# Will this change to a Trainium2 kernel pass its check?

The kernel runs 3 model parts in a row (gte, moonl, ernie) on the 8 cores of one Trainium2 chip. It is written with Tile and Bass and kept as a source tree under src/, which a build step joins into one file. The check builds it, runs it in the instruction-level simulator with the race detector on, and compares the outputs with a reference. The source before the change passes.

## The change

~~~diff
--- a/src/schedule.py
+++ b/src/schedule.py
@@ -29,13 +29,12 @@
 from src.moonl import rows as m_rows
 def loads(k):
     s, gate = k.s, stream.gate
-    values = e_loads.values(k)
-    items = g_loads.own(k) + g_loads.up_w(k) + g_loads.down_w(k) + m_loads.queries(k)
-    items += [gate(s.s_mix, 2 * SENT)] + m_loads.latent(k)
-    items += [gate(s.s_x1, 3 * SENT)] + m_loads.out_w(k) + m_loads.gate_up_w(k)
-    items += [gate(s.s_part, 3 * SENT), gate(s.dn, 4)] + e_loads.keys(k)
-    items += [gate(s.s_lat, 4 * SENT)] + m_loads.down_w(k) + e_loads.small(k) + e_loads.gate_w(k)
-    items += [gate(s.s_mmix, SENT)] + values
+    items = g_loads.own(k) + g_loads.up_w(k) + g_loads.down_w(k) + m_loads.queries(k) + m_loads.latent(k)
+    items += [gate(s.s_mix, 2 * SENT)] + m_loads.out_w(k)
+    items += [gate(s.s_x1, 3 * SENT)] + m_loads.gate_up_w(k) + m_loads.down_w(k)
+    items += [gate(s.s_part, 3 * SENT), gate(s.dn, 4)] + e_loads.keys(k) + e_loads.gate_w(k)
+    items += [gate(s.s_lat, 4 * SENT)] + e_loads.small(k)
+    items += [gate(s.vp, 4)] + e_loads.values(k)
     items += [gate(s.s_h2, 3 * SENT)] + e_loads.queries(k)
     items += [gate(s.kev_a, 8), gate(s.kev_d, 9)] + e_loads.out_w(k)
     items += [gate(s.s_mpart, 3 * SENT), gate(s.s_y, SENT)] + e_loads.up_w(k)
~~~

## Review

The diff reorders the load list in src/schedule.py: several loads move to earlier places among the gates and e_loads.values loses the s_mmix gate for a gate on s.vp at 4. How does the rest of src/schedule.py use these loads, and on which engines do they run?

~~~text
$ cat -n src/schedule.py | sed -n '1,80p'
1	from types import SimpleNamespace
2	from src.common import arena, attention, consts, params, sems, stream
3	from src.common import exchange, warm
4	from src.common.exchange import FIRST_GOT, SENT
5	from src.ernie import attn as e_attn
6	from src.ernie import keys as e_keys
7	from src.ernie import loads as e_loads
8	from src.ernie import mlp as e_mlp
9	from src.ernie import oproj as e_oproj
10	from src.ernie import plan as e_plan
11	from src.ernie import qkv as e_qkv
12	from src.gte import attn as g_attn
13	from src.gte import loads as g_loads
14	from src.gte import mlp as g_mlp
15	from src.gte import oproj as g_oproj
16	from src.gte import plan as g_plan
17	from src.gte import qkv as g_qkv
18	from src.gte import rows as g_rows
19	from src.gte import turn as g_turn
20	from src.moonl import attn as m_attn
21	from src.moonl import inp as m_inp
22	from src.moonl import lift as m_lift
23	from src.moonl import loads as m_loads
24	from src.moonl import mlp as m_mlp
25	from src.moonl import oproj as m_oproj
26	from src.moonl import plan as m_plan
27	from src.moonl import proj as m_proj
28	from src.moonl import reorder as m_reorder
29	from src.moonl import rows as m_rows
30	def loads(k):
31	    s, gate = k.s, stream.gate
32	    values = e_loads.values(k)
33	    items = g_loads.own(k) + g_loads.up_w(k) + g_loads.down_w(k) + m_loads.queries(k)
34	    items += [gate(s.s_mix, 2 * SENT)] + m_loads.latent(k)
35	    items += [gate(s.s_x1, 3 * SENT)] + m_loads.out_w(k) + m_loads.gate_up_w(k)
36	    items += [gate(s.s_part, 3 * SENT), gate(s.dn, 4)] + e_loads.keys(k)
37	    items += [gate(s.s_lat, 4 * SENT)] + m_loads.down_w(k) + e_loads.small(k) + e_loads.gate_w(k)
38	    items += [gate(s.s_mmix, SENT)] + values
39	    items += [gate(s.s_h2, 3 * SENT)] + e_loads.queries(k)
40	    items += [gate(s.kev_a, 8), gate(s.kev_d, 9)] + e_loads.out_w(k)
41	    items += [gate(s.s_mpart, 3 * SENT), gate(s.s_y, SENT)] + e_loads.up_w(k)
42	    return items
43	def sp(k):
44	    nc, s = k.nc, k.s
45	    first = g_loads.inputs(k) + g_loads.out_w(k) + g_loads.gate_w(k)
46	    stream.issue(k, first, window=sems.RING)
47	    k.pid = nc.sync.partition_id()
48	    rest = loads(k)
49	    k.at = stream.places(first + rest)
50	    stream.issue(k, rest, len(first))
51	    for arrived, n, done in ((s.l0, 2, s.done0), (s.l1, 4, s.done1)):
52	        nc.sync.wait_ge(s.rw, n)
53	        nc.sync.wait_ge(arrived, FIRST_GOT)
54	        nc.sync.nop().then_inc(done, 1)
55	def pool(k):
56	    nc, s = k.nc, k.s
57	    consts.pool(k)
58	    g_qkv.pool_fill(k)
59	    g_qkv.pool(k, k.g.wkh, k.g.wk, "wk")
60	    g_turn.pool(k)
61	    g_qkv.pool(k, k.g.wqh, k.g.wq, "wq")
62	    exchange.hello(k)
63	    consts.pool_loads(k)
64	    attention.pool(k, k.ga)
65	    g_attn.pool(k)
66	    g_oproj.pool(k)
67	    m_reorder.pool(k)
68	    g_mlp.pool(k)
69	    m_inp.pool(k)
70	    m_proj.pool(k)
71	    m_lift.pool(k)
72	    g_rows.pool(k)
73	    attention.pool(k, k.ma)
74	    e_mlp.clear(k)
75	    m_attn.pool(k)
76	    m_oproj.pool(k)
77	    m_mlp.pool(k)
78	    m_rows.pool(k)
79	    e_oproj.pool(k)
80	    e_mlp.pool(k)
~~~

The SP engine issues the loads in list order through stream.issue, and stream.places gives k.at. The gate on s.vp at 4 is new in the diff. Where are vp, the other gated semaphores and SENT set, incremented and waited on in src/?

~~~text
$ grep -rnE '\bvp\b|\bdn\b|s_lat\b|s_mmix\b|s_mix\b|s_x1\b|SENT =|GOT =' src
src/gte/mlp.py:37:    dve.wait_ge(s.dn, 4)
src/gte/attn.py:47:        exchange.to_all(k, k.g.recv[24 * part : 24 + 16 * part], k.g.mix[64 * part : 64 * part + 64, 0:x], k.s.xa, k.s.s_mix, "rearrange",
src/gte/qkv.py:42:        last.then_inc(s.vp, 1)
src/gte/qkv.py:53:        act.wait_ge(s.vp, i + 1)
src/gte/oproj.py:54:    exchange.to_die(k, [(x, g.x1T[:, x], g.x1T[:, 0], s.xx1) for x in range(1, 4)], s.s_x1)
src/moonl/proj.py:67:    for sem, sends in ((s.s_mix, 2), (s.s_x1, 3), (s.s_part, 3)):
src/moonl/proj.py:70:    exchange.to_all(k, m.krA[64:96], m.krT[64:96, :], s.xk, s.s_lat, "repeat", "R p f -> S p R f")
src/moonl/proj.py:72:    exchange.to_all(k, m.latA[:].rearrange("p r t n -> p r (t n)"), m.latT[:].rearrange("p t n -> p (t n)"), s.xl, s.s_lat, "repeat", "R p f -> S p R f")
src/moonl/proj.py:74:    exchange.to_all(k, m.qA[0:64], m.qn[:], s.xn, s.s_lat, "rearrange", "R (h d) S n -> S d R (h n)", h=2)
src/moonl/proj.py:76:    exchange.to_all(k, m.qA[64:96], m.qr[:].rearrange("p x h n -> p x (h n)"), s.xr, s.s_lat, "rearrange", "R (S d) x c -> S (x d) R c", d=16)
src/moonl/mlp.py:29:    dve.wait_ge(s.dn, 8)
src/moonl/attn.py:46:    k.nc.gpsimd.wait_ge(k.s.s_lat, 4 * SENT)
src/moonl/attn.py:48:    exchange.to_all(k, m.mixR[:], m.mix[:], k.s.xm, k.s.s_mmix, "rearrange", "R (S i) b n -> S (b i) R n", i=16)
src/moonl/lift.py:20:    last.then_inc(s.vp, 1)
src/moonl/lift.py:37:    dve.wait_ge(s.vp, 4)
src/schedule.py:34:    items += [gate(s.s_mix, 2 * SENT)] + m_loads.latent(k)
src/schedule.py:35:    items += [gate(s.s_x1, 3 * SENT)] + m_loads.out_w(k) + m_loads.gate_up_w(k)
src/schedule.py:36:    items += [gate(s.s_part, 3 * SENT), gate(s.dn, 4)] + e_loads.keys(k)
src/schedule.py:37:    items += [gate(s.s_lat, 4 * SENT)] + m_loads.down_w(k) + e_loads.small(k) + e_loads.gate_w(k)
src/schedule.py:38:    items += [gate(s.s_mmix, SENT)] + values
src/common/mlp.py:44:    last.then_inc(s.dn, 1)
src/common/mlp.py:48:        act.wait_ge(s.dn, d0 + x)
src/common/exchange.py:3:SENT = 16
src/common/exchange.py:5:FIRST_GOT = sum(FIRST_BITS.values())
src/common/exchange.py:6:GOT = 16
src/common/sems.py:5:    "qk", "raw", "rp", "vp", "vv",
src/common/sems.py:8:    "mtd", "op", "gt", "up", "ga", "hd", "dn", "pt", "su",
src/common/sems.py:13:    "s_mix", "s_x1", "s_part", "s_lat", "s_mmix", "s_h2", "s_mpart", "s_y",
~~~

The grep showed vp incremented at src/gte/qkv.py:42 and src/moonl/lift.py:20, and s_mmix sent to at src/moonl/attn.py:48, two lines after a gpsimd wait on s_lat at line 46. What does src/moonl/attn.py do around lines 46 to 48?

~~~text
$ cat -n src/moonl/attn.py | sed -n '1,60p'
1	from types import SimpleNamespace
2	from src.common import attention, exchange
3	from src.common.exchange import SENT
4	from src.moonl.config import BLOCKS, SCALE
5	def describe(k):
6	    nc, m = k.nc, k.m
7	    def bank_m(n):
8	        return k.bank.f32(n % 4, 128 * (n % 4 + 1))
9	    def bank_t(h, b):
10	        return k.bank.f32(4 + b % 2, 512 - 128 * b)
11	    def scores(n):
12	        h, b = divmod(n, 4)
13	        keys = 128 * (b + 1)
14	        nc.tensor.matmul(bank_m(n), m.mq[:, h, 128 * b : keys], m.mk[:, h, 0:keys], start=True, stop=False)
15	        return nc.tensor.matmul(bank_m(n)[:, 128 * b :], k.c.id[:], k.c.mask[:], start=False, stop=True)
16	    def scores_t(h, b):
17	        st = bank_t(h, b)
18	        nc.tensor.matmul(st, m.mk[:, h, 128 * b : 128 * b + 128], m.mq[:, h, 128 * b :], start=True, stop=False)
19	        nc.tensor.matmul(st[:, 0:128], k.c.mask[:], k.c.id[:], start=False, stop=False)
20	        diag = m.mdiag[:, 4 * h + b : 4 * h + 4].rearrange("p n q -> p (n q)")
21	        return nc.tensor.matmul(st, k.c.ones[:], diag, start=False, stop=True)
22	    def bank_v(h):
23	        return k.bank.f32(6 + h, 260).rearrange("p (b d) -> p b d", d=65)
24	    def weights(h, b):
25	        n = 512 - 128 * b
26	        return [(m.mpT[:, h, b, :n], slice(0, n))]
27	    def values(h, b):
28	        for qb in range(b, BLOCKS):
29	            last = nc.tensor.matmul(bank_v(h)[:, qb], m.mpT[:, h, b, 128 * (qb - b) : 128 * (qb - b) + 128], m.mv[:, b, h, :], start=b == 0 and qb == 0, stop=b == BLOCKS - 1)
30	        return last
31	    def normal(h):
32	        return m.mix[:, :, 64 * h : 64 * h + 64], bank_v(h)[:, :, 0:64], bank_v(h)[:, :, 64], m.mrc[:, h]
33	    return SimpleNamespace(tiles=((0, 1, 2, 3), (4, 5, 6, 7)), t=4, slots=4, m0=8, t0=15, h0=3, scores=scores, scores_t=scores_t, values=values, bank_m=bank_m, bank_t=bank_t,
34	                           weights=weights, scale=SCALE, mx=m.mmx, diag=m.mdiag, normal=normal)
35	def pe(k, a):
36	    pe, s = k.nc.tensor, k.s
37	    pe.wait_ge(s.ke, 2)
38	    pe.wait_ge(s.ko, 2)
39	    pe.wait_ge(s.qo_d, 1)
40	    pe.wait_ge(s.qo_a, 1)
41	    pe.wait_ge(s.vv, 4)
42	    pe.wait_ge(s.ones, 5)
43	    attention.pe(k, a)
44	def pool(k):
45	    m = k.m
46	    k.nc.gpsimd.wait_ge(k.s.s_lat, 4 * SENT)
47	    k.nc.gpsimd.wait_ge(k.s.nm, 5)
48	    exchange.to_all(k, m.mixR[:], m.mix[:], k.s.xm, k.s.s_mmix, "rearrange", "R (S i) b n -> S (b i) R n", i=16)
~~~

The grep showed SENT in src/common/exchange.py, and the exchange.to_all calls from which s_mmix, s_lat and s_mix are raised. Which count and which queue stand behind the s_mmix and s_lat gates?

~~~text
$ cat -n src/common/exchange.py | sed -n '1,70p'
1	from concourse.replica_groups import PhysicalAddress, get_dma_mask_from_physical, get_hbm_peer, logical_to_physical_core_id
2	ARMS = 128
3	SENT = 16
4	FIRST_BITS = {1: 16, 2: 16, 3: 16, 4: 8, 5: 8, 6: 8, 7: 8}
5	FIRST_GOT = sum(FIRST_BITS.values())
6	GOT = 16
7	def to_all(k, dst, src, arrived, sent, kind, pattern, **sizes):
8	    k.nc.gpsimd.remote_dma_broadcast_einops(dst, src, remote_sem=arrived, local_sem=sent, sizes=sizes or None, **{kind: pattern})
9	def hello(k):
10	    k.nc.gpsimd.wait_ge(k.s.ones, 2)
11	    to_all(k, k.c.hello[:], k.c.zero[0:16, 0:16], k.s.hi, k.s.sent, "repeat", "R p f -> S p R f")
12	def to_partner(k, dst, src, arrived, sent):
13	    for arm in k.nc.gpsimd.switch_core_id(n=ARMS):
14	        peer = get_hbm_peer(arm.pa)
15	        k.nc.gpsimd.remote_dma(dst, src, remote_sem=arrived, local_sem=sent, pid=peer.peer_pid, routing_id=peer.peer_routing_id,
16	                               dma_engine_mask=peer.peer_dma_mask)
17	def to_die(k, moves, sent):
18	    for arm in k.nc.gpsimd.switch_core_id(n=ARMS):
19	        for x, dst, src, arrived in moves:
20	            peer = PhysicalAddress.from_phys(logical_to_physical_core_id(arm.logical ^ x))
21	            mask = get_dma_mask_from_physical(arm.pa.phys, peer.phys)
22	            assert mask == 0xFFFF, (arm.logical, x, mask)
23	            k.nc.gpsimd.remote_dma(dst, src, remote_sem=arrived, local_sem=sent, pid=peer.pnc, routing_id=peer.rid, dma_engine_mask=mask)
24	def route_to_first(arm):
25	    first = PhysicalAddress.from_phys(logical_to_physical_core_id(arm.logical - arm.logical % 8))
26	    return first, get_dma_mask_from_physical(arm.pa.phys, first.phys)
27	def to_first(k, slots, src, arrived):
28	    for arm in k.nc.gpsimd.switch_core_id(n=ARMS):
29	        r = arm.logical % 8
30	        if r:
31	            first, mask = route_to_first(arm)
32	            assert mask.bit_count() == FIRST_BITS[r], (arm.logical, mask)
33	            k.nc.gpsimd.remote_dma(slots[r], src, remote_sem=arrived, local_sem=k.s.sent, pid=first.pnc, routing_id=first.rid, dma_engine_mask=mask)
34	            k.nc.gpsimd.sem_inc(arrived, FIRST_GOT)
35	        if r == 0 or FIRST_BITS[r] < SENT:
36	            k.nc.gpsimd.sem_inc(k.s.sent, SENT - FIRST_BITS.get(r, 0))
~~~

s_mmix rises by 16 when the send of m.mix at src/moonl/attn.py:48 is done, and gpsimd waits there for s_lat at 64 first. The new gate needs vp 4, raised in src/moonl/lift.py:20. When in lift is vp raised, and what must arrive or load before it?

~~~text
$ cat -n src/moonl/lift.py | sed -n '1,60p'
1	from src.common.exchange import GOT
2	from src.common.stream import landed
3	def blocks(ap):
4	    return ap.rearrange("p (b r i) -> p b r i", b=4, r=8)
5	def from_cores(ap):
6	    return ap.rearrange("p r (b i) -> p b r i", b=4)
7	def pe(k):
8	    pe, m, s = k.nc.tensor, k.m, k.s
9	    landed(k, pe, "mlift")
10	    pe.wait_ge(s.lp, 2)
11	    for h in range(2):
12	        for t in range(2):
13	            last = pe.matmul(k.bank.f32(h, 512, rows=(0, 64)), m.lift[:, t, h, 0:64], m.latP[:, t, :], start=t == 0, stop=t == 1)
14	        last.then_inc(s.kn, 1)
15	    pe.wait_ge(s.qx, 1)
16	    for b in range(4):
17	        for t in range(2):
18	            last = pe.matmul(k.bank.f32(2, 512)[:, 128 * b : 128 * b + 128].rearrange("p (h e) -> p h e", h=2), m.latP[:, t, b * 128 : b * 128 + 128],
19	                             m.lift[:, t, :, 64:128], start=t == 0, stop=t == 1)
20	    last.then_inc(s.vp, 1)
21	def act(k):
22	    act, m, s = k.nc.scalar, k.m, k.s
23	    for h in range(2):
24	        act.wait_ge(s.kn, h + 1)
25	        act.copy(m.mk[0:64, h, :], k.bank.f32(h, 512, rows=(0, 64))).then_inc(s.ke, 1)
26	    act.wait_ge(s.xn, GOT)
27	    act.wait_ge(s.xr, GOT)
28	    act.copy(blocks(m.mq[0:96, 1]), from_cores(m.qA[:, :, 64:128])).then_inc(s.qo_a, 1)
29	def dve(k):
30	    dve, m, s = k.nc.vector, k.m, k.s
31	    dve.wait_ge(s.xl, GOT)
32	    for t in range(2):
33	        dve.tensor_copy(blocks(m.latP[:, t]), from_cores(m.latA[:, :, t])).then_inc(s.lp, 1)
34	    dve.wait_ge(s.xn, GOT)
35	    dve.wait_ge(s.xr, GOT)
36	    dve.tensor_copy(blocks(m.mq[0:96, 0]), from_cores(m.qA[:, :, 0:64])).then_inc(s.qo_d, 1)
37	    dve.wait_ge(s.vp, 4)
38	    dve.tensor_copy(m.mv[:, :, :, 0:64], k.bank.f32(2, 512).rearrange("p (b h e) -> p b h e", b=4, h=2)).then_inc(s.vv, 1)
39	def pool(k):
40	    pool, m, s = k.nc.gpsimd, k.m, k.s
41	    pool.memset(m.mv[:, :, :, 64:65], 1.0).then_inc(s.ones, 1)
42	    pool.wait_ge(s.ones, 3)
43	    for t in (m.mq, m.mk):
44	        pool.memset(t[96:128], 0.0).then_inc(s.ones, 1)
45	    pool.wait_ge(s.ones, 5)
46	    pool.wait_ge(s.xk, GOT)
47	    for h in range(2):
48	        pool.tensor_copy(blocks(m.mk[64:96, h]), from_cores(m.krA[64:96])).then_inc(s.ko, 1)
~~~

The lift lines belong to the vp gate; the loaded tiles themselves come from e_loads and m_loads in the diff. Which tiles do the load lists of src/ernie/loads.py fill?

~~~text
$ grep -rnE . src/ernie/loads.py
1:from concourse import bass
2:from src.common.stream import by_row, load, pieces
3:def cache(k, name, dst, source):
4:    half = k.pid % 2
5:    src = k.ins[source][:, :, :, :].rearrange("(i c x) h (p t) d -> c x h i p t d", c=4, x=2, p=128)[bass.ds(k.pid // 2, 1)].squeeze(0)
6:    return [load(name, dst[:, 3 * j + i], src[bass.ds(core, 1), bass.ds(half, 1), i].squeeze(0).squeeze(0))
7:            for j, core in enumerate((half, 1 - half)) for i in range(3)]
8:def keys(k):
9:    return cache(k, "kc", k.e.kc, "ernie_k_past")
10:def values(k):
11:    return cache(k, "vc", k.e.vc, "ernie_v_past")
12:def small(k):
13:    e = k.e
14:    return pieces("ewk", e.ewk[:], by_row(k, "ernie_w_k"), 8) + pieces("ewv", e.ewv[:], by_row(k, "ernie_w_v"), 8) + pieces("ewd", e.ewd[:], by_row(k, "ernie_w_down"), 3)
15:def queries(k):
16:    return pieces("ewq", k.e.ewq[:], by_row(k, "ernie_w_q"), 2)
17:def out_w(k):
18:    return pieces("ewo", k.e.ewo[:], by_row(k, "ernie_w_o"), 2)
19:def gate_w(k):
20:    return pieces("ewg", k.e.ewg[:], by_row(k, "ernie_w_gate"), 4)
21:def up_w(k):
22:    return pieces("ewu", k.e.ewu[:], by_row(k, "ernie_w_up"), 4)
~~~

vp reaches its last count at src/moonl/lift.py:20 after the matmul on bank 2, mlift landed and lp at 2; e_loads fills e.vc, e.kc, e.ewk, e.ewv, e.ewd and e.ewg. Where in src/ do these tiles get their addresses?

~~~text
$ grep -rnE '(place|plan|arena|at)\(|\bvc\b|\bkc\b|ewk|ewg|ewd' src/ernie/plan.py
6:KEYS = stack(W0, W1, ("kc", (P, 6, 11, 128), BF), ("ewg", (P, 8, 384), BF))
7:CACHE = stack(W3, W3 + 34 * KB, ("kT", (P, 66, 128), BF), ("vc", (P, 6, 11, 128), BF))
9:SMALL = stack(W2 + 22 * KB + 512, W3, ("ewk", (P, 8, 128), BF), ("ewv", (P, 8, 128), BF), ("ewd", (P, 3, 1024), BF))
~~~

src/ernie/plan.py:6-9 places kc and ewg in W0 to W1, vc behind kT in W3, and ewk, ewv, ewd at W2 plus 22 KB plus 512. Which tiles of the other plans share these windows?

~~~text
$ grep -rnE 'stack\(|^ *W[0-9]\b.*=|^W[0-9]|BASE|^ +\("[a-zA-Z0-9]+", \(|^(KB|P|TOP|LIMIT)\b' src
src/gte/plan.py:3:KEEP = stack(LAND, LAND + 16 * KB, ("land0", (80, 8, 768), BF), ("recv", (40, 8, 192), BF))
src/gte/plan.py:4:MLP = stack(W0, W1, ("wg", (P, 6, 768), BF), ("wu", (P, 6, 768), BF), ("wd", (P, 6, 768), BF))
src/gte/plan.py:5:WO = stack(W1, W2, ("woA", (P, 4, 768), BF), ("woB", (P, 2, 768), BF))
src/gte/plan.py:6:IN = stack(
src/gte/plan.py:8:    ("x", (P, 5, 768), BF), ("cs", (P, 2, 5, 32), BF), ("cs4", (P, 5, 2, 128), BF), ("wq", (P, 6, 192), BF), ("wk", (P, 6, 192), BF), ("wv", (P, 6, 192), BF),
src/gte/plan.py:9:    ("wqh", (P, 6, 2, 128), BF), ("wkh", (P, 6, 2, 128), BF), ("bv", (1, 192), BF), ("xT", (P, 6, 640), BF),
src/gte/plan.py:11:ATT = stack(
src/gte/plan.py:13:    ("mix", (P, 3, 192), BF), ("cosT", (P, 640), BF), ("sinT", (P, 640), BF), ("raw", (P, 3, 2, 320), BF), ("q", (P, 2, 320), BF), ("qm", (P, 640), BF), ("kk", (P, 2, 640), BF), ("t", (P, 2, 2, 320), BF),
src/gte/plan.py:14:    ("v", (P, 5, 3, 65), BF), ("pT", (P, 2, 5, 384), BF), ("diag", (P, 8, 128), BF), ("mx", (P, 8), F32), ("rc", (P, 2, 3), F32),
src/gte/plan.py:16:OWN = stack(ACTS_END - 3 * KB, ACTS_END, ("xo", (80, 768), BF), ("xoT", (P, 6, 80), BF))
src/gte/plan.py:17:ACT = stack(
src/gte/plan.py:19:    ("y0T", (P, 6, 80), BF), ("rows", (80, 768), BF), ("zb", (P, 6, 80), BF), ("z", (P, 6, 80), F32), ("c", (P, 6, 80), F32), ("xg", (P, 6, 80), F32), ("sq", (P, 6, 80), BF),
src/gte/plan.py:20:    ("rs", (P, 80), F32), ("x1", (P, 6, 80), F32), ("x1T", (P, 4, 6, 80), BF), ("act", (P, 2, 320), F32), ("hid", (P, 6, 320), BF), ("part", (P, 3, 480), BF),
src/gte/plan.py:21:    ("psum", (P, 3, 480), BF), ("u", (P, 480), F32), ("mT", (P, 6, 80), BF),
src/ernie/plan.py:5:KEEP = {**stack(LATER, LATER + 2 * KB, ("h2R", (24, 1024), BF)), **stack(LATER + 2 * KB, LATER + 5 * KB, ("parts", (P, 8, 192), BF)), **stack(LATER + 5 * KB, LATER + 6 * KB, ("x2A", (P, 8, 24), F32))}
src/ernie/plan.py:6:KEYS = stack(W0, W1, ("kc", (P, 6, 11, 128), BF), ("ewg", (P, 8, 384), BF))
src/ernie/plan.py:7:CACHE = stack(W3, W3 + 34 * KB, ("kT", (P, 66, 128), BF), ("vc", (P, 6, 11, 128), BF))
src/ernie/plan.py:8:PROJ = stack(W3 + 34 * KB, END, ("ewq", (P, 8, 1024), BF))
src/ernie/plan.py:9:SMALL = stack(W2 + 22 * KB + 512, W3, ("ewk", (P, 8, 128), BF), ("ewv", (P, 8, 128), BF), ("ewd", (P, 3, 1024), BF))
src/ernie/plan.py:10:OUT = stack(W0, W0 + 17 * KB, ("ewo", (P, 8, 1024), BF))
src/ernie/plan.py:11:MLP = stack(W2, W3, ("ewu", (P, 8, 384), BF))
src/ernie/plan.py:12:PARTNER = stack(moonl.BASE, moonl.ACT["x2"][0], ("x6", (P, 2, 8, 3), BF), ("xoR", (P, 8, 3), F32))
src/ernie/plan.py:13:ACTS = stack(
src/ernie/plan.py:15:    ("esq", (P, 2, 8, 3), BF), ("exg", (P, 2, 8, 3), F32), ("ers", (P, 6), F32), ("eh6", (P, 2, 8, 3), BF), ("qk", (P, 10, 6), F32), ("et", (P, 9, 6), F32), ("eq6", (P, 9, 6), BF),
src/ernie/plan.py:16:    ("m1", (P, 48), F32), ("m2", (P, 48), F32), ("m3", (48, 1), F32), ("dg", (48, 48), BF), ("pT", (P, 11, 48), BF), ("pn", (P, 48), F32), ("pvn", (P, 48), F32), ("tot", (P, 48), F32),
src/ernie/plan.py:17:    ("emix", (P, 48), BF), ("xoS", (P, 8, 3), F32), ("ex2", (P, 8, 3), F32), ("esq2", (P, 8, 3), BF), ("exg2", (P, 8, 3), F32), ("ers2", (P, 3), F32), ("eh2", (P, 8, 3), BF), ("h2A", (P, 8, 24), BF),
src/ernie/plan.py:18:    ("eact", (P, 72), F32), ("ehid", (P, 3, 24), BF), ("epart", (P, 192), BF), ("yT", (P, 8, 24), BF),
src/ernie/plan.py:20:ROWS = {**stack(moonl.ACT["mhid"][0], moonl.ACT["mpart"][0], ("erows", (24, 1024), BF)), **stack(moonl.ACT["mact"][0] + 2 * KB, moonl.ACT["mhid"][0], ("hrow", (3, 1024), BF))}
src/moonl/plan.py:3:KEEP = stack(LAND + 16 * KB, LAND_END, ("land1", (64, 8, 1024), BF), ("latA", (P, 8, 2, 64), BF), ("krA", (96, 8, 64), BF), ("qA", (96, 8, 128), BF))
src/moonl/plan.py:4:MLP = {**stack(W1, W2, ("mwd", (P, 6, 1024), BF)), **stack(W2, W3, ("mwg", (P, 8, 704), BF), ("mwu", (P, 8, 704), BF))}
src/moonl/plan.py:5:OUT = stack(W3 + 34 * KB, END, ("mwo", (P, 8, 1024), BF))
src/moonl/plan.py:6:IN = stack(W3, W3 + 34 * KB, ("wq9", (P, 9, 12, 128), BF), ("wkv", (P, 8, 288), BF), ("lift", (P, 2, 2, 128), BF), ("tab", (64, 2, 16), BF), ("tab8", (64, 2, 8, 16), BF))
src/moonl/plan.py:7:BASE = ACTS + 1920 + 960 + 1536
src/moonl/plan.py:8:ATT = stack(
src/moonl/plan.py:9:    BASE, ACTS_END,
src/moonl/plan.py:10:    ("msq", (P, 6, 64), BF), ("mxg", (P, 8, 64), F32), ("mrs", (P, 64), F32), ("h", (P, 8, 64), BF), ("csT", (P, 2, 64), BF), ("qn", (P, 8, 64), BF), ("qr", (P, 2, 2, 64), BF),
src/moonl/plan.py:11:    ("mt", (P, 4, 2, 64), F32), ("kt", (64, 4, 16), F32), ("ss", (64, 1), F32), ("junk", (64, 256), BF), ("lat", (64, 256), BF), ("kr", (64, 32), BF), ("latT", (P, 2, 64), BF),
src/moonl/plan.py:12:    ("krT", (96, 64), BF), ("latP", (P, 2, 512), BF), ("mq", (P, 2, 512), BF), ("mk", (P, 2, 512), BF), ("mv", (P, 4, 2, 65), BF), ("mpT", (P, 2, 4, 512), BF),
src/moonl/plan.py:13:    ("mdiag", (P, 8, 128), BF), ("mmx", (P, 8), F32), ("mrc", (P, 2, 4), F32), ("mix", (P, 4, 128), BF),
src/moonl/plan.py:15:ACT = stack(
(50 lines in all)
~~~

The plan lines show the moonl IN stack at W3 (wq9, wkv, lift, tab, tab8), which vc overlaps, mwd at W1 over woA and woB, and mwo at W3 plus 34 KB. Open hazards: latent lost the s_mix gate, mwo went from s_x1 to s_mix, mwd from s_lat to s_x1, vc from s_mmix to vp. Which gte tiles lie at those addresses?

~~~text
$ cat -n src/gte/plan.py | sed -n '1,30p'
1	from src.common.arena import ACTS, ACTS_END, KB, LAND, W0, W1, W2, W3, stack
2	from src.common.isa import BF, F32, P
3	KEEP = stack(LAND, LAND + 16 * KB, ("land0", (80, 8, 768), BF), ("recv", (40, 8, 192), BF))
4	MLP = stack(W0, W1, ("wg", (P, 6, 768), BF), ("wu", (P, 6, 768), BF), ("wd", (P, 6, 768), BF))
5	WO = stack(W1, W2, ("woA", (P, 4, 768), BF), ("woB", (P, 2, 768), BF))
6	IN = stack(
7	    W2, W3,
8	    ("x", (P, 5, 768), BF), ("cs", (P, 2, 5, 32), BF), ("cs4", (P, 5, 2, 128), BF), ("wq", (P, 6, 192), BF), ("wk", (P, 6, 192), BF), ("wv", (P, 6, 192), BF),
9	    ("wqh", (P, 6, 2, 128), BF), ("wkh", (P, 6, 2, 128), BF), ("bv", (1, 192), BF), ("xT", (P, 6, 640), BF),
10	)
11	ATT = stack(
12	    ACTS, ACTS_END,
13	    ("mix", (P, 3, 192), BF), ("cosT", (P, 640), BF), ("sinT", (P, 640), BF), ("raw", (P, 3, 2, 320), BF), ("q", (P, 2, 320), BF), ("qm", (P, 640), BF), ("kk", (P, 2, 640), BF), ("t", (P, 2, 2, 320), BF),
14	    ("v", (P, 5, 3, 65), BF), ("pT", (P, 2, 5, 384), BF), ("diag", (P, 8, 128), BF), ("mx", (P, 8), F32), ("rc", (P, 2, 3), F32),
15	)
16	OWN = stack(ACTS_END - 3 * KB, ACTS_END, ("xo", (80, 768), BF), ("xoT", (P, 6, 80), BF))
17	ACT = stack(
18	    ACTS + 1920, ACTS_END - 3 * KB,
19	    ("y0T", (P, 6, 80), BF), ("rows", (80, 768), BF), ("zb", (P, 6, 80), BF), ("z", (P, 6, 80), F32), ("c", (P, 6, 80), F32), ("xg", (P, 6, 80), F32), ("sq", (P, 6, 80), BF),
20	    ("rs", (P, 80), F32), ("x1", (P, 6, 80), F32), ("x1T", (P, 4, 6, 80), BF), ("act", (P, 2, 320), F32), ("hid", (P, 6, 320), BF), ("part", (P, 3, 480), BF),
21	    ("psum", (P, 3, 480), BF), ("u", (P, 480), F32), ("mT", (P, 6, 80), BF),
22	)
23	PLAN = {**KEEP, **MLP, **WO, **IN, **ATT, **OWN, **ACT}
~~~

src/gte/plan.py puts no tile at or above W3; woA and woB in W1 face mwd, still behind s_x1. How do stream.issue and stream.places assign semaphores in the new order: can a landed wait be met by another load's increments, and what does issue wait for?

~~~text
$ cat -n src/common/stream.py | sed -n '1,75p'
1	from src.common.sems import RING
2	WINDOW = 6
3	def load(name, dst, src):
4	    return (name, dst, src)
5	def gate(sem, count):
6	    return (None, sem, count)
7	def places(items):
8	    at = {}
9	    for i, (name, _, _) in enumerate(x for x in items if x[0]):
10	        at.setdefault(name, []).append(i)
11	    return at
12	def issue(k, items, i=0, window=WINDOW):
13	    sp, ring = k.nc.sync, k.s.ring
14	    for name, a, b in items:
15	        if name is None:
16	            sp.wait_ge(a, b)
17	            continue
18	        for j in (i - RING, i - window):
19	            if j >= 0 and (j == i - window or window < RING):
20	                sp.wait_ge(ring[j % RING], 16 * (j // RING + 1))
21	        sp.dma_start(a, b).then_inc(ring[i % RING], 16)
22	        i += 1
23	def landed(k, engine, name):
24	    for i in k.at[name][-RING:]:
25	        engine.wait_ge(k.s.ring[i % RING], 16 * (i // RING + 1))
26	def pieces(name, dst, src, tiles):
27	    n = dst.shape[1]
28	    return [load(name, dst[:, t : min(t + tiles, n)], src[:, t : min(t + tiles, n)]) for t in range(0, n, tiles)]
29	def by_row(k, name):
30	    return k.ins[name][:, :].rearrange("(t p) n -> p t n", p=128)
~~~

src/common/stream.py:18-20 makes load i of the rest list wait for load i minus RING and load i minus 6 (the first list, issued with window=sems.RING, waits for load i minus RING), so ring counts stay ordered. The earlier grep over src gives s_mmix one waiter, the gate the diff deletes; m.mix may now be overwritten while src/moonl/attn.py:48 still reads it. Which moonl or ernie tiles lie over m.mix, and who waits on later landed loads, xm or s_h2?

~~~text
$ grep -rnE '^    (BASE|ACTS|LATER|moonl\.|[A-Z]+_?[A-Z]*,|[A-Z]+ \+ ).*,$|\("(mixR|mpart|x2|mhid|mact|mm|ex6|x6)", \(|landed\(k, [a-z_]+, "(e|m|kc|vc)|s\.xm\b|s_h2|^    ACTS|m\.mix\b' src
src/gte/plan.py:12:    ACTS, ACTS_END,
src/gte/plan.py:18:    ACTS + 1920, ACTS_END - 3 * KB,
src/ernie/attn.py:28:    landed(k, pe, "vc")
src/ernie/plan.py:12:PARTNER = stack(moonl.BASE, moonl.ACT["x2"][0], ("x6", (P, 2, 8, 3), BF), ("xoR", (P, 8, 3), F32))
src/ernie/plan.py:14:    moonl.ACT["x2"][0], moonl.ACT["mact"][0],
src/ernie/oproj.py:11:    landed(k, pe, "ewo")
src/ernie/keys.py:7:    landed(k, pe, "kc")
src/moonl/proj.py:9:    landed(k, pe, "mwkv")
src/moonl/attn.py:32:        return m.mix[:, :, 64 * h : 64 * h + 64], bank_v(h)[:, :, 0:64], bank_v(h)[:, :, 64], m.mrc[:, h]
src/moonl/attn.py:48:    exchange.to_all(k, m.mixR[:], m.mix[:], k.s.xm, k.s.s_mmix, "rearrange", "R (S i) b n -> S (b i) R n", i=16)
src/moonl/reorder.py:4:    landed(k, pool, "mwq")
src/moonl/plan.py:9:    BASE, ACTS_END,
src/moonl/plan.py:16:    BASE, ACTS_END,
src/moonl/plan.py:17:    ("mixR", (64, 8, 128), BF), ("x2", (P, 8, 64), F32), ("xg2", (P, 8, 64), F32), ("rs2", (P, 64), F32), ("h2", (P, 4, 8, 64), BF),
src/moonl/plan.py:18:    ("mact", (P, 2, 512), F32), ("mhid", (P, 6, 256), BF), ("mpart", (P, 3, 512), BF), ("mrecv", (P, 3, 512), BF), ("y1T", (P, 8, 64), BF),
src/moonl/lift.py:9:    landed(k, pe, "mlift")
src/moonl/inp.py:33:    landed(k, pool, "mtab")
src/moonl/oproj.py:12:    landed(k, pe, "mwo")
src/moonl/oproj.py:16:    pe.wait_ge(s.xm, GOT)
src/moonl/oproj.py:45:    exchange.to_die(k, [(x, k.m.h2[:, x], k.m.h2[:, 0], k.s.xx2) for x in range(1, 4)], k.s.s_h2)
src/schedule.py:39:    items += [gate(s.s_h2, 3 * SENT)] + e_loads.queries(k)
src/common/consts.py:10:    CONST, CONST_END,
src/common/sems.py:13:    "s_mix", "s_x1", "s_part", "s_lat", "s_mmix", "s_h2", "s_mpart", "s_y",
~~~

src/moonl/plan.py:17-18 lays mixR to y1T from BASE, and by these sizes y1T ends before m.mix; any following line is not shown. Pool lines 76-80 of src/schedule.py follow the m.mix send, which line 75 makes. Which later lines wait for sent counters, clear or drain semaphores at the kernel's end, and what else lies over m.mix?

~~~text
$ grep -rnE 'sends|s\.sent\b|wait_ge\(.*SENT|clear|drain|barrier|^    (nc|k\.nc)\.|^(ACTS|LATER|LAND|W0|W1|W2|W3|END)\b.*=|^ACTS|^    \("([^exwvpcm]|m[^1aitdx])|s_mmix|for (sem|s) in' src
src/gte/turn.py:60:    nc.vector.wait_ge(s.boot, 16)
src/gte/turn.py:61:    nc.vector.tensor_copy(c.id[:], c.id_f[:]).then_inc(s.boot, 1)
src/gte/turn.py:67:    nc.vector.wait_ge(s.csp, 1)
src/gte/turn.py:68:    nc.vector.tensor_copy(c.qkb[:], k.bank.bf(4, 4)).then_inc(s.par, 1)
src/gte/turn.py:77:    k.nc.scalar.wait_ge(k.s.own, 1)
src/gte/turn.py:78:    k.nc.scalar.copy(k.g.xoT[:].rearrange("p t n -> p (t n)"), k.bank.bf(1, 480)).then_inc(k.s.own, 1)
src/gte/turn.py:83:    nc.gpsimd.tensor_copy(rows(0), spread(g.cs[:, 0], 2, 4)).then_inc(s.cs4, 1)
src/gte/turn.py:85:    nc.gpsimd.tensor_copy(rows(1)[:, :, 0:2], spread(g.cs[:, 1], 2, 2)).then_inc(s.cs4, 1)
src/gte/turn.py:86:    nc.gpsimd.tensor_scalar(rows(1)[:, :, 2:4], spread(g.cs[:, 1], 2, 2), -1.0, None, op0=ALU.mult).then_inc(s.cs4, 1)
src/gte/attn.py:39:    k.nc.tensor.wait_ge(k.s.rp, 15)
src/gte/attn.py:40:    k.nc.tensor.wait_ge(k.s.vv, 3)
src/gte/attn.py:41:    k.nc.tensor.wait_ge(k.s.ones, 2)
src/gte/attn.py:44:    k.nc.gpsimd.wait_ge(k.s.hi, GOT)
src/gte/attn.py:45:    k.nc.gpsimd.wait_ge(k.s.nm, 3)
src/gte/rows.py:15:    k.nc.gpsimd.wait_ge(k.s.rw, 1)
src/gte/plan.py:19:    ("y0T", (P, 6, 80), BF), ("rows", (80, 768), BF), ("zb", (P, 6, 80), BF), ("z", (P, 6, 80), F32), ("c", (P, 6, 80), F32), ("xg", (P, 6, 80), F32), ("sq", (P, 6, 80), BF),
src/gte/plan.py:20:    ("rs", (P, 80), F32), ("x1", (P, 6, 80), F32), ("x1T", (P, 4, 6, 80), BF), ("act", (P, 2, 320), F32), ("hid", (P, 6, 320), BF), ("part", (P, 3, 480), BF),
src/gte/qkv.py:88:    k.nc.gpsimd.memset(g.diag[:, 7, :], 0.0)
src/gte/qkv.py:89:    k.nc.gpsimd.memset(g.pT[:, :, :, 320:384], 1.0)
src/gte/qkv.py:90:    k.nc.gpsimd.memset(g.v[:, :, :, 64:65], 1.0).then_inc(k.s.ones, 1)
src/gte/oproj.py:35:    k.nc.scalar.wait_ge(k.s.mtd, 1)
src/gte/oproj.py:53:    k.nc.gpsimd.wait_ge(s.no, 1)
src/ernie/mlp.py:37:def clear(k):
src/ernie/mlp.py:38:    k.nc.gpsimd.wait_ge(k.s.ko, 2)
src/ernie/mlp.py:39:    k.nc.gpsimd.wait_ge(k.s.qo_d, 1)
src/ernie/mlp.py:40:    k.nc.gpsimd.wait_ge(k.s.qo_a, 1)
src/ernie/mlp.py:41:    k.nc.gpsimd.memset(k.e.x2A[:, 1:8, :], 0.0).then_inc(k.s.ones, 1)
src/ernie/mlp.py:42:    k.nc.gpsimd.memset(k.e.parts[:, 1:8, :], 0.0).then_inc(k.s.ones, 1)
src/ernie/mlp.py:43:    k.nc.gpsimd.wait_ge(k.s.ones, 7)
src/ernie/mlp.py:46:    k.nc.gpsimd.wait_ge(s.ed, 2)
src/ernie/plan.py:4:LATER = moonl.KEEP["latA"][0]
src/ernie/plan.py:13:ACTS = stack(
src/ernie/oproj.py:57:    exchange.to_partner(k, e.xoR[:], e.xoS[:], s.xo, s.sent)
src/ernie/oproj.py:59:    exchange.to_all(k, e.h2R[:], e.hrow[:], s.xh, s.sent, "repeat", "R i n -> S (R i) n")
src/moonl/proj.py:67:    for sem, sends in ((s.s_mix, 2), (s.s_x1, 3), (s.s_part, 3)):
src/moonl/proj.py:68:        pool.wait_ge(sem, sends * SENT)
src/moonl/mlp.py:38:    k.nc.gpsimd.wait_ge(k.s.y3, 1)
src/moonl/attn.py:46:    k.nc.gpsimd.wait_ge(k.s.s_lat, 4 * SENT)
src/moonl/attn.py:47:    k.nc.gpsimd.wait_ge(k.s.nm, 5)
src/moonl/attn.py:48:    exchange.to_all(k, m.mixR[:], m.mix[:], k.s.xm, k.s.s_mmix, "rearrange", "R (S i) b n -> S (b i) R n", i=16)
(84 lines in all)
~~~

The truncated listing of 84 lines did not show the kernel's end, nor a line of src/moonl/plan.py after 18, so clearing at the end and full cover over m.mix stay open. The complete s_mmix grep showed one send at src/moonl/attn.py:48 and one wait, the deleted gate. Does the race checker accept increments that no engine waits for?

## Verdict

1. The change moves latent ahead of the first gate of the list and out_w, down_w and gate_w behind earlier gates, and exchanges the s_mmix gate before values for vp at 4.
2. Memory: vc follows kT in W3 (src/ernie/plan.py:7) and covers lift and wkv (src/moonl/plan.py:6). PE increments vp at src/moonl/lift.py:20 after the lift matmuls; the s_lat gate still precedes it. Proj readers of tab were not read, so that part is likely covered.
3. latent and mwo lie at or above W3, where src/gte/plan.py names no W-window tile. mwd faces woA and woB in W1, now behind s_x1; their readers were not read, so that is open but likely closed. ewg keeps the same s_part and dn gates as kc.
4. Ring: src/common/stream.py:18-20 waits, in the rest list, for load i minus RING and load i minus 6, so counts stay ordered. mlift loads before the vp gate, so no cycle was seen.
5. The heaviest risk is s_mmix. src/moonl/attn.py:48 passes it as local_sem (src/common/exchange.py:7-8). A grep over src showed one wait, the gate at src/schedule.py:38, which the change deletes. Pool waits for s_lat at line 46, but for no s_mmix.
6. Nothing now orders the send's completion increments with a wait or with clearing at the end. The listed overlays (mixR to y1T) do not reach m.mix by their sizes, so an unordered semaphore weighs more than a data race. The end of the kernel was not read; a semaphore race is likely.

Forecast: semaphore race.

## The check

~~~text
tile_stack_gte_moonl_ernie.py: 43 modules, 1728 lines
E   concourse.bass_interp.WorkerRaceCondition: Worker process crashed during simulation: 2 (exit code 1), 3 (exit code 1), 4 (exit code 1), 5 (exit code 1), 6 (exit code 1), 7 (exit code 1), 8 (exit code 1)
E   Worker 2 raised bass_rust.SemaphoreRace: Pool (I-8267) clears semaphore 219:s_mmix from 16 to 0 but is not ordered after these increments of it, which may then land after it:
E     Pool (I-2369) (incremented it to 16)
E   (The other workers' errors are in this exception's `raised`, and on stderr.)
1 failed
~~~

## Finding the cause

The check reported a semaphore race: Pool I-8267 clears s_mmix from 16 to 0 with the increment by Pool I-2369 unordered. A wait on s_mmix that the clear follows is one candidate cure. How do lines 30 to 42 of src/schedule.py stand now, and what do the lines below 80 show about the kernel's end?

~~~text
$ cat -n src/schedule.py | sed -n '28,105p'
28	from src.moonl import reorder as m_reorder
29	from src.moonl import rows as m_rows
30	def loads(k):
31	    s, gate = k.s, stream.gate
32	    items = g_loads.own(k) + g_loads.up_w(k) + g_loads.down_w(k) + m_loads.queries(k) + m_loads.latent(k)
33	    items += [gate(s.s_mix, 2 * SENT)] + m_loads.out_w(k)
34	    items += [gate(s.s_x1, 3 * SENT)] + m_loads.gate_up_w(k) + m_loads.down_w(k)
35	    items += [gate(s.s_part, 3 * SENT), gate(s.dn, 4)] + e_loads.keys(k) + e_loads.gate_w(k)
36	    items += [gate(s.s_lat, 4 * SENT)] + e_loads.small(k)
37	    items += [gate(s.vp, 4)] + e_loads.values(k)
38	    items += [gate(s.s_h2, 3 * SENT)] + e_loads.queries(k)
39	    items += [gate(s.kev_a, 8), gate(s.kev_d, 9)] + e_loads.out_w(k)
40	    items += [gate(s.s_mpart, 3 * SENT), gate(s.s_y, SENT)] + e_loads.up_w(k)
41	    return items
42	def sp(k):
43	    nc, s = k.nc, k.s
44	    first = g_loads.inputs(k) + g_loads.out_w(k) + g_loads.gate_w(k)
45	    stream.issue(k, first, window=sems.RING)
46	    k.pid = nc.sync.partition_id()
47	    rest = loads(k)
48	    k.at = stream.places(first + rest)
49	    stream.issue(k, rest, len(first))
50	    for arrived, n, done in ((s.l0, 2, s.done0), (s.l1, 4, s.done1)):
51	        nc.sync.wait_ge(s.rw, n)
52	        nc.sync.wait_ge(arrived, FIRST_GOT)
53	        nc.sync.nop().then_inc(done, 1)
54	def pool(k):
55	    nc, s = k.nc, k.s
56	    consts.pool(k)
57	    g_qkv.pool_fill(k)
58	    g_qkv.pool(k, k.g.wkh, k.g.wk, "wk")
59	    g_turn.pool(k)
60	    g_qkv.pool(k, k.g.wqh, k.g.wq, "wq")
61	    exchange.hello(k)
62	    consts.pool_loads(k)
63	    attention.pool(k, k.ga)
64	    g_attn.pool(k)
65	    g_oproj.pool(k)
66	    m_reorder.pool(k)
67	    g_mlp.pool(k)
68	    m_inp.pool(k)
69	    m_proj.pool(k)
70	    m_lift.pool(k)
71	    g_rows.pool(k)
72	    attention.pool(k, k.ma)
73	    e_mlp.clear(k)
74	    m_attn.pool(k)
75	    m_oproj.pool(k)
76	    m_mlp.pool(k)
77	    m_rows.pool(k)
78	    e_oproj.pool(k)
79	    e_mlp.pool(k)
80	    for sem, sends in ((s.s_mpart, 3), (s.s_y, 1), (s.sent, 7)):
81	        nc.gpsimd.wait_ge(sem, sends * SENT)
82	def pe(k):
83	    k.pid_pe = k.nc.tensor.partition_id()
84	    k.nc.tensor.wait_ge(k.s.ones, 1)
85	    warm.keep(k, 6, 7)
86	    g_turn.pe(k, (0, 1, 2))
87	    g_turn.pe_biases(k)
88	    g_qkv.pe(k, 0)
89	    g_turn.pe(k, (3, 4))
90	    g_turn.pe_tables(k)
91	    g_qkv.pe(k, 1)
92	    g_qkv.pe(k, 2)
93	    g_qkv.pe_values(k)
94	    g_attn.pe(k, k.ga)
95	    g_turn.pe_own(k)
96	    params.pe(k)
97	    g_oproj.pe(k)
98	    g_mlp.pe(k)
99	    m_inp.pe(k)
100	    m_proj.pe(k)
101	    g_rows.pe(k)
102	    e_keys.pe(k)
103	    m_lift.pe(k)
104	    m_attn.pe(k, k.ma)
105	    m_oproj.pe(k)
~~~

The message names the clear of s_mmix and its increment. Does check.log list another semaphore or access whose order is missing, beside the s_mmix report?

~~~text
$ grep -rnE 'Race|clears semaphore|incremented|Worker [0-9]' check.log
16:Worker 6 failed:
29:bass_rust.SemaphoreRace: Pool (I-8267) clears semaphore 219:s_mmix from 16 to 0 but is not ordered after these increments of it, which may then land after it:
31:Worker 7 failed:
44:bass_rust.SemaphoreRace: Pool (I-8267) clears semaphore 219:s_mmix from 16 to 0 but is not ordered after these increments of it, which may then land after it:
46:Worker 8 failed:
59:bass_rust.SemaphoreRace: Pool (I-8267) clears semaphore 219:s_mmix from 16 to 0 but is not ordered after these increments of it, which may then land after it:
61:Worker 3 failed:
74:bass_rust.SemaphoreRace: Pool (I-8267) clears semaphore 219:s_mmix from 16 to 0 but is not ordered after these increments of it, which may then land after it:
76:Worker 2 failed:
89:bass_rust.SemaphoreRace: Pool (I-8267) clears semaphore 219:s_mmix from 16 to 0 but is not ordered after these increments of it, which may then land after it:
91:Worker 4 failed:
104:bass_rust.SemaphoreRace: Pool (I-8267) clears semaphore 219:s_mmix from 16 to 0 but is not ordered after these increments of it, which may then land after it:
106:Worker 5 failed:
119:bass_rust.SemaphoreRace: Pool (I-8267) clears semaphore 219:s_mmix from 16 to 0 but is not ordered after these increments of it, which may then land after it:
134:E   concourse.bass_interp.WorkerRaceCondition: Worker process crashed during simulation: 2 (exit code 1), 3 (exit code 1), 4 (exit code 1), 5 (exit code 1), 6 (exit code 1), 7 (exit code 1), 8 (exit code 1)
135:E   Worker 2 raised bass_rust.SemaphoreRace: Pool (I-8267) clears semaphore 219:s_mmix from 16 to 0 but is not ordered after these increments of it, which may then land after it:
136:E     Pool (I-2369) (incremented it to 16)
~~~

The s_mmix send starts on gpsimd and its clear is by Pool at the end. Which lines of src/ now name s_mmix, s_h2, s_mpart or s_y, so that a wait can be placed beside the ones that guard the other sends?

~~~text
$ grep -rnE 's_mmix|s_h2|s_mpart|s_y\b' src
src/moonl/mlp.py:37:        exchange.to_die(k, [(x, k.m.mrecv[:, x - 1], k.m.mpart[:, x - 1], arrived)], s.s_mpart)
src/moonl/mlp.py:39:    exchange.to_partner(k, k.e.x6[:, 1], k.e.x6[:, 0], k.s.xy, k.s.s_y)
src/moonl/attn.py:48:    exchange.to_all(k, m.mixR[:], m.mix[:], k.s.xm, k.s.s_mmix, "rearrange", "R (S i) b n -> S (b i) R n", i=16)
src/moonl/oproj.py:45:    exchange.to_die(k, [(x, k.m.h2[:, x], k.m.h2[:, 0], k.s.xx2) for x in range(1, 4)], k.s.s_h2)
src/schedule.py:38:    items += [gate(s.s_h2, 3 * SENT)] + e_loads.queries(k)
src/schedule.py:40:    items += [gate(s.s_mpart, 3 * SENT), gate(s.s_y, SENT)] + e_loads.up_w(k)
src/schedule.py:80:    for sem, sends in ((s.s_mpart, 3), (s.s_y, 1), (s.sent, 7)):
src/common/sems.py:13:    "s_mix", "s_x1", "s_part", "s_lat", "s_mmix", "s_h2", "s_mpart", "s_y",
~~~

src/schedule.py:80-81 shows Pool's closing waits on s_mpart, s_y and sent; s_mmix is absent there, and lines 32-40 hold no gate for it. check.log lists no other race than this one, on seven workers. Does adding s_mmix, one send, to the closing waits on line 80 order the clear?

The message names s_mmix: Pool's clear from 16 to 0 (I-8267) is not ordered after the increment to 16 that Pool I-2369 brings. src/moonl/attn.py:48 starts that send through src/common/exchange.py:7-8 with s_mmix as local_sem, so the increment lands whenever the transfer ends, and Pool's program order does not cover it. Before the change the one wait was the SP gate gate(s.s_mmix, SENT) ahead of values. The change puts gate(s.vp, 4) in its place at src/schedule.py:37, which PE raises in src/moonl/lift.py:20 and which says nothing of the send. Pool's closing waits at src/schedule.py:80-81 cover s_mpart, s_y and sent, not s_mmix. One send of 16 is due, so a wait for one SENT on Pool orders the clear and leaves the early values load as it is.

~~~diff
--- a/src/schedule.py
+++ b/src/schedule.py
@@ -77,7 +77,7 @@
     m_rows.pool(k)
     e_oproj.pool(k)
     e_mlp.pool(k)
-    for sem, sends in ((s.s_mpart, 3), (s.s_y, 1), (s.sent, 7)):
+    for sem, sends in ((s.s_mmix, 1), (s.s_mpart, 3), (s.s_y, 1), (s.sent, 7)):
         nc.gpsimd.wait_ge(sem, sends * SENT)
 def pe(k):
     k.pid_pe = k.nc.tensor.partition_id()
~~~

The kernel likely passes. Pool waits for s_mmix at 16 after its last stage, so the clear follows the increment; the wait delays no load, and the report was the one race in check.log. The risk left is an access to m.mix or W3 that the stopped run did not reach.

~~~text
tile_stack_gte_moonl_ernie.py: 43 modules, 1728 lines
Relative error of output 0 in the simulator: 3.685e-03
Relative error of output 1 in the simulator: 6.470e-03
Relative error of output 2 in the simulator: 8.131e-03
1 passed
~~~

## Why

The send of m.mix at src/moonl/attn.py:48 passes s_mmix as local_sem, through src/common/exchange.py:7-8. Before the change, the one wait on s_mmix in src/ was SP's gate ahead of the values loads in src/schedule.py. The change put gate(s.vp, 4) there, and the loop of closing waits in pool named s_mpart, s_y and sent. The check then raised SemaphoreRace: Pool's clear of s_mmix from 16 to 0 was not ordered after its increment to 16. With (s.s_mmix, 1) added to that loop and the new load order kept, the check passed. In these versions, the check passed where SP's gate or Pool's closing wait waited for s_mmix at 16, and failed where neither did, although the vp gate stood in the old gate's place.

Read before the verdict: src/schedule.py:1-80, src/moonl/attn.py:1-60, src/common/exchange.py:1-70, src/moonl/lift.py:1-60, src/gte/plan.py:1-30, src/common/stream.py:1-75.
